# Will this change to a Trainium2 kernel pass its check?

The kernel runs 4 model parts in a row (eva02, gmlpl, whispd, pythia410) on the 8 cores of one Trainium2 chip. It is written with Tile and Bass and kept as a source tree under src/, which a build step joins into one file. The check builds it, runs it in the instruction-level simulator with the race detector on, and compares the outputs with a reference. The source before the change passes.

## The change

~~~diff
--- a/src/eva02/ffn.py
+++ b/src/eva02/ffn.py
@@ -6,12 +6,12 @@
 from src.eva02 import config as c
 class Gate:
     def __init__(self, env, s, p, k, w, pair_of, free=None):
-        self.env, self.s, self.p, self.w, self.pair_of, self.done = env, s, p, w, pair_of, {}
-        nc = env.nc
-        for i, pair in pair_of.items():
+        self.env, self.s, self.p, self.k, self.w, self.pair_of, self.done = env, s, p, k, w, pair_of, {}
+    def biases(self):
+        for pair in self.pair_of.values():
             for g in range(2):
-                nc.tensor.matmul(env.arena.pair(pair, c.FF)[:, g, :], lhsT=k.ones[:], rhs=p.bgu[:, g, :], start=True, stop=False)
-        s.keep(s.now("pe"), k.ones)
+                mm = self.env.nc.tensor.matmul(self.env.arena.pair(pair, c.FF)[:, g, :], lhsT=self.k.ones[:], rhs=self.p.bgu[:, g, :], start=True, stop=False)
+        self.s.keep(self.s.pe(mm), self.k.ones)
     def part(self, i, kt):
         nc, p, w = self.env.nc, self.p, self.w
         ps = self.env.arena.pair(self.pair_of[i], c.FF)
@@ -50,6 +50,7 @@
         self.env, self.p, self.k, self.w, self.pair, self.i = env, p, k, w, pair, w.n - 1
     def start(self, s):
         self.gate = Gate(self.env, s, self.p, self.k, self.w, {self.i: self.pair})
+        self.gate.biases()
         for kt in range(c.KT):
             self.gate.block(kt)
         prime(self.env, s, self.k, Act.Silu)
--- a/src/eva02/steps.py
+++ b/src/eva02/steps.py
@@ -79,10 +79,15 @@
     g = ffn.Gate(env, s, p, k, w, {i: pair_of[i] for i in slots})
     ready = None
     if 0 in slots:
-        ready = turn_slots(env, s, k, w.rows, w.ht, (4, 5, 6), p.cols2, "g_m", "b_m", (1, 3, 5), g.block, extra=extra)
+        def ahead():
+            g.biases()
+            if extra:
+                extra()
+        ready = turn_slots(env, s, k, w.rows, w.ht, (4, 5, 6), p.cols2, "g_m", "b_m", (1, 3, 5), g.block, extra=ahead)
         s.keep(ready[-3:], pairs[2], pairs[3])
         s.keep(ready, p.cols2.cols)
     else:
+        g.biases()
         for kt in range(c.KT):
             g.block(kt)
     for i in slots:
--- a/src/pythia410/attention.py
+++ b/src/pythia410/attention.py
@@ -53,17 +53,18 @@
     nc = env.nc
     ps = env.arena.bank(banks[0], 2 * c.B).rearrange("p (b h) -> p b h", h=2)
     new = env.arena.bank(banks[1], 2 * c.B)
+    wait(nc.tensor, new_ready)
+    t = s.pe(nc.tensor.matmul(new, lhsT=k.ones[:], rhs=p.pn[:], start=True, stop=True))
     wait(nc.tensor, ready)
     for b in range(c.B):
         part, at = divmod(b, c.SPLIT[0])
         mm = nc.tensor.matmul(ps[:, b, :], lhsT=p.vc[part][:, at, :], rhs=p.pt[:, b::c.B], start=True, stop=True)
-    wait(nc.tensor, new_ready)
-    t = s.pe(nc.tensor.matmul(new, lhsT=k.ones[:], rhs=p.pn[:], start=True, stop=True))
     wait(nc.vector, t)
     for h in range(2):
         rows = slice(64 * h, 64 * h + 64)
         u = s.dve(nc.vector.tensor_tensor(out=p.new[rows, :], in0=new[rows, h * c.B:(h + 1) * c.B], in1=p.vt[rows, :], op=Alu.mult))
-    wait(nc.vector, u)
+    t = s.pe(mm)
+    wait(nc.vector, t, u)
     for h in range(2):
         rows = slice(64 * h, 64 * h + 64)
         u = s.dve(nc.vector.tensor_tensor(out=p.mixt[rows, :], in0=ps[rows, :, h], in1=p.new[rows, :], op=Alu.add))
--- a/src/schedule.py
+++ b/src/schedule.py
@@ -40,8 +40,10 @@
     w.cols.clear(env)
     eload.first(env, e, stream)
     wload.mask(env, w)
+    wload.source(env, w, stream)
     eload.second(env, e, stream)
-    wload.source(env, w, stream)
+    wload.small(env, w, stream)
+    wload.attention_weights(env, w, stream)
     eva.project(env, k, e, pipe)
     Source(env, w, k, env.fill)
     eload.third(env, e, stream)
@@ -49,15 +51,16 @@
         eva.attend(env, pipe, 4, turn_over=True)
         m.scatter(ea.part[:], a=16)
     gload.win(env, g, stream, after=ea.land)
-    eva.columns(env, k, e.cols2, w.cols, warmers=5)
     k.select(env)
+    eva.attend(env, pipe, 2)
+    eva.columns(env, k, e.cols2, w.cols)
     with meet(env, "a", *[r[:] for r in ea.rows]) as m:
-        eva.attend(env, pipe, 3)
+        eva.attend(env, pipe, 1)
         eva.own_rows(env, k, e, pipe)
         for part in ea.xn:
             m.gather(part[:], SPREAD, a=16)
     gload.rows(env, g, stream, after=ea.rows[-1])
-    wload.attention_weights(env, w, stream)
+    gload.wout(env, g, stream)
     with meet(env, "b", eb.land[:]) as m:
         eva.attend(env, pipe)
         m.scatter(eb.part[:], a=16)
@@ -69,10 +72,10 @@
         eva.own_norm(env, k, e, "b", 2)
         m.gather(eb.xn[0][:], SPREAD, a=16)
     eva.pieces(env, 3, (7, 6, 0))
-    gload.wout(env, g, stream, after=eb.rows[0])
     with meet(env, "a", ea.land[:]) as m:
         eva.down(env, k, e, "a")
         m.scatter(ea.part[:], a=16)
+    wload.ffn_weights(env, w, stream, after=ea.land)
     eva.gate_and_seeds(env, k, e, 1)
     with meet(env, "a", *[r[:] for r in ga.rows], env.y0[0:2]) as m:
         eva.finish(env, k, e, "a", 1, OwnNorm(env, ga))
@@ -91,7 +94,6 @@
         m.gather(ga.st_rows[:], STATS)
     wenter.residual_rows(env, w)
     eva.store(env, ea)
-    wload.ffn_weights(env, w, stream)
     wload.output_weights(env, w, stream, "o", after=ga.st_all)
     pload.down(env, q, stream, 0)
     gmlp.project_main(env, k, g, "a")
@@ -130,17 +132,16 @@
         whisp.join(env, k, w, enter)
         m.gather(w.xn2[:], whisp.TO_ALL)
         m.gather(gb.st_rows[:], STATS)
-    with meet(env, "b", eb.land[:, 2:3, :]) as m:
-        m.scatter(eb.part[:, 2:3, :], a=16)
     pload.up(env, q, stream, after=w.xn)
     pload.values(env, q, stream, 1)
     pload.bias_rows(env, q, stream)
     gmlp.store(env, ga)
     eva.columns(env, k, q.cols)
     pythia.turn_keys(env, k, q, pcache.CHUNKS[:3], warmers=3)
-    with meet(env, "a", w.land[:, 0, :], w.y[:]) as m:
+    with meet(env, "a", w.land[:, 0, :], eb.land[:, 2:3, :], w.y[:]) as m:
         whisp.feed_forward(env, k, w, lambda s: pcache.clear(env, s, q))
         m.scatter(w.pd[:], whisp.TO_OWNERS, a=wc.OWN)
+        m.scatter(eb.part[:, 2:3, :], a=16)
         whisp.seed_finish(env, k, w)
         gmlp.norm_gate(env, k, g, "b")
         pythia.turn_keys(env, k, q, pcache.CHUNKS[3:], (4, 5), (0, 1, 2))
--- a/src/whispd/load.py
+++ b/src/whispd/load.py
@@ -6,8 +6,9 @@
     s = env.src
     stream.load(
         [(p.mem, p.mem[:], s("whispd_mem").rearrange("(i p) d -> p i d", p=128))],
-        [(p.wckv, p.wckv[:, :, i, :], by_k(env, n)) for i, n in enumerate(("ck", "cv"))],
-        p.cols.loads() + [(p.bv, p.bv[:, i, :], s("whispd_b_" + n).unsqueeze(0)) for i, n in enumerate(("v", "cv"))])
+        [(p.wckv, p.wckv[:, :, i, :], by_k(env, n)) for i, n in enumerate(("ck", "cv"))])
+def small(env, p, stream):
+    stream.load(p.cols.loads() + [(p.bv, p.bv[:, i, :], env.src("whispd_b_" + n).unsqueeze(0)) for i, n in enumerate(("v", "cv"))])
 def attention_weights(env, p, stream, after=None):
     s = env.src
     stream.load(
--- a/src/whispd/steps.py
+++ b/src/whispd/steps.py
@@ -57,7 +57,7 @@
         seed_rows(env, s, ps, [(k.ones[:, :c.OWN], p.brow[1]), (mine, p.hi), (mine, p.lo)])
         def beside():
             prime(env, s, k, Act.Gelu_apprx_tanh)
-            env.fill.put(s, 2, (7, 6))
+            env.fill.put(s, 1)
         u = cross_attention.weigh(env, s, p, 4, cross_attention.join(env, s, p, k, beside))
         ticks = back(env, s, ps, p.cmixt, p.wco, u)
         s.keep(ticks[-1], p.cmixt, p.wco, p.brow[1], p.hi, p.lo, k.own[c.OWN], k.ones)
~~~

## Review

The change moves loads, attend pieces, a collective and matmul orders across several files. What does the main schedule in src/schedule.py order around these moves, in its first 80 lines?

~~~text
$ cat -n src/schedule.py | sed -n '1,80p'
1	from concourse import mybir
2	from concourse.mybir import dt
3	from src.common.constants import Constants
4	from src.common.env import Env
5	from src.common.exchange import SPREAD, STATS, meet
6	from src.common.stream import Stream
7	from src.common.warm import Fill
8	from src.eva02 import config as ec
9	from src.eva02 import load as eload
10	from src.eva02 import steps as eva
11	from src.eva02.attention import Pipeline
12	from src.eva02.ffn import LastSlot, normalize
13	from src.eva02.pieces import Pieces as EvaPieces
14	from src.eva02.plan import Plan as EvaPlan
15	from src.gmlpl import config as gc
16	from src.gmlpl import load as gload
17	from src.gmlpl import steps as gmlp
18	from src.gmlpl.enter import OwnNorm
19	from src.gmlpl.output import own_rows
20	from src.gmlpl.pieces import Enter, Pieces as GmlpPieces
21	from src.gmlpl.plan import Plan as GmlpPlan
22	from src.pythia410 import cache as pcache
23	from src.pythia410 import config as pc
24	from src.pythia410 import load as pload
25	from src.pythia410 import steps as pythia
26	from src.pythia410.plan import Plan as PythiaPlan
27	from src.whispd import config as wc
28	from src.whispd import enter as wenter
29	from src.whispd import load as wload
30	from src.whispd import steps as whisp
31	from src.whispd.plan import Plan as WhispPlan
32	from src.whispd.source import Source
33	ZONES = (("const", 1792), ("front", 43520), ("main", 22528), ("wave_a", 33920), ("wave_b", 44288), ("side", 58496), ("link", 8192))
34	ORDERED = {mybir.EngineType.PE, mybir.EngineType.Activation, mybir.EngineType.DVE, mybir.EngineType.Pool}
35	TO_DRAM = "R (b a) d -> S b (R a) d"
36	def program(env, k, stream, e, g, w, q):
37	    ea, eb, ga, gb = e.w["a"], e.w["b"], g.w["a"], g.w["b"]
38	    pipe = Pipeline(env, e, k, 2)
39	    e.cols2.clear(env)
40	    w.cols.clear(env)
41	    eload.first(env, e, stream)
42	    wload.mask(env, w)
43	    eload.second(env, e, stream)
44	    wload.source(env, w, stream)
45	    eva.project(env, k, e, pipe)
46	    Source(env, w, k, env.fill)
47	    eload.third(env, e, stream)
48	    with meet(env, "a", ea.land[:]) as m:
49	        eva.attend(env, pipe, 4, turn_over=True)
50	        m.scatter(ea.part[:], a=16)
51	    gload.win(env, g, stream, after=ea.land)
52	    eva.columns(env, k, e.cols2, w.cols, warmers=5)
53	    k.select(env)
54	    with meet(env, "a", *[r[:] for r in ea.rows]) as m:
55	        eva.attend(env, pipe, 3)
56	        eva.own_rows(env, k, e, pipe)
57	        for part in ea.xn:
58	            m.gather(part[:], SPREAD, a=16)
59	    gload.rows(env, g, stream, after=ea.rows[-1])
60	    wload.attention_weights(env, w, stream)
61	    with meet(env, "b", eb.land[:]) as m:
62	        eva.attend(env, pipe)
63	        m.scatter(eb.part[:], a=16)
64	    with meet(env, "a", ea.st_all[:]) as m:
65	        eva.gate_and_sums(env, k, e, 2)
66	        m.gather(ea.st_rows[:], STATS)
67	    eva.low(env, e, "a")
68	    with meet(env, "b", eb.rows[0][:]) as m:
69	        eva.own_norm(env, k, e, "b", 2)
70	        m.gather(eb.xn[0][:], SPREAD, a=16)
71	    eva.pieces(env, 3, (7, 6, 0))
72	    gload.wout(env, g, stream, after=eb.rows[0])
73	    with meet(env, "a", ea.land[:]) as m:
74	        eva.down(env, k, e, "a")
75	        m.scatter(ea.part[:], a=16)
76	    eva.gate_and_seeds(env, k, e, 1)
77	    with meet(env, "a", *[r[:] for r in ga.rows], env.y0[0:2]) as m:
78	        eva.finish(env, k, e, "a", 1, OwnNorm(env, ga))
79	        for part in ga.xn:
80	            m.gather(part[:], SPREAD, a=16)
~~~

The first 80 lines show the eva rounds. What follows in lines 81 to 160, in particular the collective on eb.land and the ffn_weights load?

~~~text
$ cat -n src/schedule.py | sed -n '81,160p'
81	        m.gather(ea.out[:], TO_DRAM, a=16)
82	    last = LastSlot(env, e, k, eb, 0)
83	    with meet(env, "b", eb.st_all[:]) as m:
84	        eva.gate(env, k, e, "b", [1], (0, 2))
85	        eva.gate_last(env, last)
86	        gmlp.ahead(env, k, g)
87	        eva.finish_last(env, last)
88	        m.gather(eb.st_rows[:], STATS)
89	    with meet(env, "a", ga.st_all[:]) as m:
90	        gmlp.project_in(env, k, g, "a", main=False)
91	        m.gather(ga.st_rows[:], STATS)
92	    wenter.residual_rows(env, w)
93	    eva.store(env, ea)
94	    wload.ffn_weights(env, w, stream)
95	    wload.output_weights(env, w, stream, "o", after=ga.st_all)
96	    pload.down(env, q, stream, 0)
97	    gmlp.project_main(env, k, g, "a")
98	    eva.collect_hidden(env, k, e, "b")
99	    down = EvaPieces(env, e, k, eb)
100	    down.down(env.fill)
101	    with meet(env, "a", w.land[:, 0, :], ga.land[:], w.xb[:], env.y1[0:2], eb.land[:, 0:2, :], w.mg[:]) as m:
102	        gmlp.mix(env, k, g, lambda s: normalize(env, s, eb, None))
103	        m.scatter(g.part3[:], whisp.TO_OWNERS, a=wc.OWN)
104	        gmlp.partials(env, k, g)
105	        m.scatter(ga.part[:], a=16)
106	        whisp.enter_rows(env, k, w, g.bout, 1)
107	        m.gather(w.y1[:], whisp.TO_ALL)
108	        eva.pieces(env, 2, (7, 5))
109	        gmlp.finish(env, k, g, "a", ea.out, 1)
110	        m.gather(ga.out[:], TO_DRAM, a=16)
111	        whisp.self_norm(env, k, w)
112	        m.scatter(eb.part[:, 0:2, :], a=16)
113	        whisp.self_attend(env, k, w)
114	        pload.keys(env, q, stream, pcache.CHUNKS[:3], after=w.ht)
115	        m.gather(w.mix[:], STATS)
116	    down.rest(env.fill)
117	    enter = Enter(env, g, k, gb)
118	    with meet(env, "a", gb.rows[0][:], w.pays[:]) as m:
119	        norm = OwnNorm(env, gb)
120	        eva.finish(env, k, e, "b", 2, norm)
121	        whisp.cross_enter(env, k, w, lambda s: norm.apply(s, eb.out, None))
122	        m.gather(gb.xn[0][:], SPREAD, a=16)
123	        whisp.cross_attend(env, k, w)
124	        m.scatter(w.pay[:], "R (S a) n -> S a R n", a=wc.OWN)
125	    wload.output_weights(env, w, stream, "co", after=w.mixt)
126	    pload.keys(env, q, stream, pcache.CHUNKS[3:])
127	    pload.down(env, q, stream, 1)
128	    pload.attention_weights(env, q, stream, after=w.pays)
129	    with meet(env, "a", w.xn[:], gb.st_all[:]) as m:
130	        whisp.join(env, k, w, enter)
131	        m.gather(w.xn2[:], whisp.TO_ALL)
132	        m.gather(gb.st_rows[:], STATS)
133	    with meet(env, "b", eb.land[:, 2:3, :]) as m:
134	        m.scatter(eb.part[:, 2:3, :], a=16)
135	    pload.up(env, q, stream, after=w.xn)
136	    pload.values(env, q, stream, 1)
137	    pload.bias_rows(env, q, stream)
138	    gmlp.store(env, ga)
139	    eva.columns(env, k, q.cols)
140	    pythia.turn_keys(env, k, q, pcache.CHUNKS[:3], warmers=3)
141	    with meet(env, "a", w.land[:, 0, :], w.y[:]) as m:
142	        whisp.feed_forward(env, k, w, lambda s: pcache.clear(env, s, q))
143	        m.scatter(w.pd[:], whisp.TO_OWNERS, a=wc.OWN)
144	        whisp.seed_finish(env, k, w)
145	        gmlp.norm_gate(env, k, g, "b")
146	        pythia.turn_keys(env, k, q, pcache.CHUNKS[3:], (4, 5), (0, 1, 2))
147	        whisp.finish(env, k, w)
148	        m.gather(w.y2own[:], whisp.TO_ALL)
149	    pload.values(env, q, stream, 0, after=w.y)
150	    with meet(env, "b", env.y0[2:5]) as m:
151	        eva.finish_rest(env, k, e, 1)
152	        m.gather(eb.out[:], TO_DRAM, a=16)
153	    pcache.tables(env, q)
154	    GmlpPieces(env, g, k, gb).output(env.fill)
155	    eva.pieces(env, 3)
156	    with meet(env, "a", gb.land[:], q.land[:, 0, :], env.y1[2:4], q.y[:]) as m:
157	        pythia.tokens(env, k, q, w.y)
158	        eva.pieces(env, len(env.fill.left))
159	        m.scatter(gb.part[:], a=16)
160	        whisp.store(env, w)
~~~

Where are the eva tiles placed in src/eva02/plan.py?

~~~text
$ cat -n src/eva02/plan.py | sed -n '1,67p'
1	from src.common.arena import F32
2	from src.common.columns import Columns
3	from src.common.norm import NormBuffers, STATS
4	from src.eva02 import config as c
5	class Plan:
6	    def __init__(self, env, k):
7	        a, s = env.arena, env.src
8	        t = a["front"].take
9	        self.x = [t(f"e_x{i}", [128, c.D]) for i in range(c.SLOTS)]
10	        self.xn = [t(f"e_xn{i}", [128, c.D]) for i in range(c.SLOTS)]
11	        self.ht = t("e_ht", [128, c.KT, c.TOKENS])
12	        self.wk, self.wq, self.wv = (t(f"e_w{n}", [128, c.KT, c.COLS]) for n in "kqv")
13	        self.cs = t("e_cs", [128, 2, c.SLOTS, 32])
14	        self.csx = t("e_csx", [128, 2, c.SLOTS, 128])
15	        self.ga16 = t("e_ga16", [128, 2, c.KT])
16	        self.ga = t("e_ga", [128, 2, c.KT], F32)
17	        self.raw = t("e_rawk", [128, c.TOKENS])
18	        self.ln1 = [NormBuffers(a["front"], f"e_ln1_{i}", 128, c.D, k.power) for i in range(c.SLOTS)]
19	        self.turnsin = [t("e_turnsin0", [128, c.TOKENS])]
20	        a["front"].rewind()
21	        self.wgu = t("e_wgu", [128, c.KT, 2, c.FF])
22	        self.wdown = t("e_wdown", [c.FFW, c.FFK, c.D])
23	        t = a["main"].take
24	        self.brow = [None, t("e_brow1", [1, c.D])]
25	        self.bgu = t("e_bgu", [1, 2, c.FF])
26	        self.silu = [t(f"e_silu{i}", [128, c.FF]) for i in range(2)]
27	        vec = [(n, s("eva02_" + n), 128) for n in ("g_m", "b_m")] + [(n, s("eva02_" + n), c.FFW) for n in ("g_hid", "b_hid")]
28	        self.cols2 = Columns(env, a["main"], "e2", 6, vec)
29	        env.main_free = a["main"].at
30	        self.brow[0] = t("e_brow0", [1, c.D])
31	        self.cos = t("e_cos", [128, c.TOKENS])
32	        self.sin = t("e_sin", [128, c.TOKENS])
33	        self.rot = t("e_rot", [128, 128])
34	        self.turnsin.append(t("e_turnsin1", [128, 384]))
35	        self.bq8 = t("e_bq8", [128, 1], F32)
36	        self.kk = t("e_kk", [128, c.TOKENS])
37	        self.v = t("e_v", [128, c.SLOTS, c.COLS])
38	        self.neg = [t(f"e_neg{i}", [128, 1], F32) for i in range(2)]
39	        self.sum = [t(f"e_sum{i}", [128, 1], F32) for i in range(2)]
40	        self.p = [t(f"e_p{i}", [128, c.TOKENS]) for i in range(2)]
41	        self.pt = [t(f"e_pt{i}", [128, c.TOKENS]) for i in range(2)]
42	        self.wo = t("e_wo", [128, c.D])
43	        self.w = {w: Wave(env, a["wave_" + w], k, w) for w in c.WAVES}
44	        self.cols = Columns(env, a["main"], "e", 6, [(n, s("eva02_" + n), 128) for n in ("b_q", "b_k", "b_v")])
45	class Wave:
46	    def __init__(self, env, zone, k, w):
47	        t, n, own = zone.take, len(c.WAVES[w]), c.own_rows(w)
48	        self.name, self.slots, self.own, self.n = w, c.WAVES[w], own, n
49	        self.land = t(f"e_land_{w}", [128, n, c.D])
50	        parts, width = range(c.PARTS[w]), c.D // c.PARTS[w]
51	        self.rows = [t(f"e_rows{i}_{w}", [128, n, width]) for i in parts]
52	        self.ht = t(f"e_ht2_{w}", [128, c.KT, n * 128])
53	        self.part = t(f"e_part_{w}", [128, n, c.D])
54	        self.raw = t(f"e_raw_{w}", [128, n * 128])
55	        self.q = t(f"e_q_{w}", [128, n * 128])
56	        self.mixt = t(f"e_mixt_{w}", [128, n * 128])
57	        self.xo = t(f"e_xo_{w}", [own, c.D])
58	        self.x1 = t(f"e_x1_{w}", [own, c.D], F32)
59	        self.xn = [t(f"e_xn2{i}_{w}", [own, width]) for i in parts]
60	        self.ln = NormBuffers(zone, f"e_ln2_{w}", own, c.D, k.power)
61	        self.hid = t(f"e_hid_{w}", [128, n, c.FF])
62	        self.hst = t(f"e_hst_{w}", [128, n, STATS], F32)
63	        self.st_rows = t(f"e_str_{w}", [n * STATS, 128], F32)
64	        self.st_all = t(f"e_sta_{w}", [n * STATS, 8, 128], F32)
65	        self.mv = t(f"e_mv_{w}", [128, n, 2], F32)
66	        self.hidt = t(f"e_hidt_{w}", [c.FFW, c.FFK, n * 128])
67	        self.out = env.arena["link"].take(f"e_out_{w}", [own, c.D])
~~~

What do the eva steps in src/eva02/steps.py up to line 80 do with banks and ticks, and where do fill pieces and gates stand?

~~~text
$ cat -n src/eva02/steps.py | sed -n '1,80p'
1	from concourse.mybir import ActivationFunctionType as Act
2	from src.common import shared_stats
3	from src.common.rows import turn_slots
4	from src.common.section import Section, wait
5	from src.common.warm import prime, warm
6	from src.eva02 import config as c
7	from src.eva02 import ffn, front, own
8	def project(env, k, p, pipe):
9	    pairs, a = env.arena.pairs, env.arena
10	    w, wb = p.w["a"], p.w["b"]
11	    with Section(env, "eva_front") as s:
12	        warm(env, s, k, 12)
13	        tabs = front.Tables(env, s, p, k)
14	        normed = front.norm(env, s, p, {3: tabs.small})
15	        tabs.expand()
16	        ready = front.turn(env, s, p, k, normed, tabs)
17	        raw, qraw = front.keys_queries(env, s, p, w, ready)
18	        tabs.turn(ready)
19	        kr = front.Rotation(env, s, p, p.raw[:], p.kk[:], slice(0, c.TOKENS), a.pair(2, front.HALF), p.turnsin[0][:])
20	        qa = front.Rotation(env, s, p, w.raw[:], w.q[:], slice(0, 256), a.bank(3, 256), p.turnsin[1][:, :256])
21	        qb = front.Rotation(env, s, p, wb.raw[:], wb.q[:], slice(256, 640), a.bank(5, 384), p.turnsin[0][:, :384])
22	        qa.swap(qraw, ready)
23	        kr.swap(raw, ready)
24	        qbraw = front.queries(env, s, p, wb, 7, tabs.copied, None)
25	        kr.cosine(raw, tabs.done, on_pool=True)
26	        qa.cosine(qraw, tabs.done)
27	        qa.sine()
28	        kr.sine()
29	        qa.add()
30	        kr.add()
31	        pipe.use(s).begin([qa.done, kr.done], [raw, [qa.read, qraw]])
32	        qb.swap(qbraw, kr.read)
33	        vdone = front.values(env, s, p, [tabs.copied, qbraw], ready)
34	        qb.cosine(qbraw, tabs.done)
35	        qb.sine(kr.done)
36	        qb.add()
37	        s.keep(kr.done, p.raw, p.kk)
38	        s.keep(qa.done, w.raw, w.q)
39	        s.keep(qb.done, wb.raw, wb.q)
40	        s.keep(s.now("pe"), p.ht, p.wk, p.wq, p.wv, p.rot, k.ident)
41	        s.keep(vdone, p.v, pairs[3], pairs[4])
42	        s.keep(raw, pairs[0])
43	        s.keep([qa.read, qraw], pairs[1])
44	        s.keep([kr.read, qb.read], pairs[2])
45	        s.keep(qb.done, *p.turnsin, p.cos, p.sin, p.cols.cols)
46	        s.keep(vdone, p.cols.cols, p.bq8)
47	def columns(env, k, *sets, warmers=0):
48	    with Section(env, "columns") as s:
49	        for cols in sets:
50	            t = cols.turn(env, k.ident, s)
51	            s.keep(t, cols.cols, *env.arena.homes([cols.bank]))
52	        s.used[7] = t
53	        warm(env, s, k, warmers)
54	def pieces(env, n, banks=(7, 6)):
55	    if n:
56	        with Section(env, "pieces") as s:
57	            env.fill.put(s, n, banks)
58	def attend(env, pipe, rounds=None, turn_over=False):
59	    with Section(env, "eva_attend") as s:
60	        pipe.use(s)
61	        pipe.run(rounds) if rounds else pipe.finish()
62	        if turn_over:
63	            pipe.turn_over()
64	def own_rows(env, k, p, pipe):
65	    pair = pipe.take()[0]
66	    with Section(env, "eva_own_a") as s:
67	        own.seed_attention(env, s, p, k, p.w["a"], pair)
68	        ticks = own.sum_attention(env, s, k, p.w["a"], pair)
69	        own.norm_attention(env, s, k, p.w["a"], pair, ticks, pipe.use(s))
70	def own_norm(env, k, p, wave, pair):
71	    with Section(env, f"eva_own_{wave}") as s:
72	        own.norm_attention(env, s, k, p.w[wave], pair, [None, None])
73	def low(env, p, wave):
74	    with Section(env, f"eva_low_{wave}") as s:
75	        own.low(env, s, p.w[wave])
76	def gate_slots(env, s, k, p, w, slots, pair_of=(0, 1, 0), extra=None, beside=None):
77	    pairs = env.arena.pairs
78	    prime(env, s, k, Act.Silu)
79	    g = ffn.Gate(env, s, p, k, w, {i: pair_of[i] for i in slots})
80	    ready = None
~~~

The front zone is rewound before e_wgu is placed. columns uses the bank in cols.bank after attend(2). What do the rest of the Pipeline, its finish and turn_over do, so that a split 2 plus 1 equals 3?

~~~text
$ cat -n src/eva02/attention.py | sed -n '76,145p'
76	        mix = self.env.arena.bank(6, 128)
77	        wait(nc.tensor, self.copied.get(u), self.mixed.get(u // 2 - 1), self.s.used.get(6))
78	        for j in range(c.SLOTS):
79	            mm = nc.tensor.matmul(mix[rows, :], lhsT=p.v[:, j, rows], rhs=p.pt[u % 2][:, j * 128:(j + 1) * 128], start=j == 0, stop=j == c.SLOTS - 1)
80	        t = self.valued[u] = self.s.pe(mm)
81	        self.s.keep(t, p.v, p.pt[u % 2], self.env.arena.pairs[3])
82	        if h == 1:
83	            wait(nc.scalar, t)
84	            t = self.mixed[u // 2] = self.s.act(nc.scalar.activation(out=w.mixt[:, slot * 128:(slot + 1) * 128], in_=mix, func=Act.Identity, bias=p.cols("b_v")))
85	            self.s.keep(t, w.mixt, p.cols.cols, self.env.arena.pairs[3])
86	            for half in range(2):
87	                self.rows.append(lambda s, bank, half=half: self.out(s, bank, w, slot, half, u // 2))
88	            if w.name == "a" or self.last:
89	                self.urge_rows()
90	    def urge_rows(self):
91	        while self.rows:
92	            self.env.fill.urge(self.rows.pop(0))
93	    def out(self, s, bank, w, slot, half, i):
94	        nc, p, ps, cols = self.nc, self.p, self.env.arena.bank(bank), slice(half * 512, half * 512 + 512)
95	        wait(nc.tensor, self.mixed.get(i) if s is self.s else None)
96	        t = s.pe(nc.tensor.matmul(ps, lhsT=w.mixt[:, slot * 128:(slot + 1) * 128], rhs=p.wo[:, cols], start=True, stop=True))
97	        yield
98	        on_dve = bank % 2 == 0
99	        wait(nc.vector if on_dve else nc.scalar, t)
100	        u = s.dve(nc.vector.tensor_copy(w.part[:, slot, cols], ps)) if on_dve else s.act(nc.scalar.copy(w.part[:, slot, cols], ps))
101	        s.keep(t, w.mixt, p.wo)
102	        s.keep(u, w.part)
103	        return u
104	    def begin(self, ready, freed):
105	        self.freed = freed
106	        wait(self.nc.tensor, ready)
107	        for u in range(2):
108	            self.scores(u)
109	        for u in range(2):
110	            self.maximum(u)
111	            self.exponential(u)
112	        self.ahead = True
113	    def run(self, rounds):
114	        for _ in range(rounds):
115	            r = self.round
116	            if r + 1 < self.n and not self.ahead:
117	                self.maximum(r + 1)
118	                self.exponential(r + 1)
119	            self.round, self.ahead = r + 1, False
120	            if r + 2 < self.n:
121	                self.scores(r + 2)
122	            self.env.fill.put(self.s) or warm(self.env, self.s, self.k, self.warmers)
123	            if r < self.n:
124	                self.normalize(r)
125	                self.transpose(r)
126	            if 0 <= r - 1 < self.n:
127	                self.copy(r - 1)
128	                self.values(r - 1)
129	    def turn_over(self):
130	        r, self.round = self.round, self.round + 1
131	        self.env.fill.put(self.s)
132	        self.copy(r - 1)
133	        self.values(r - 1)
134	        self.maximum(r + 1)
135	        self.scores(r + 2)
136	        self.env.fill.put(self.s, 2, (7, 6))
137	        warm(self.env, self.s, self.k, 4)
138	        self.exponential(r + 1)
139	        self.normalize(r)
140	        self.transpose(r)
141	    def finish(self):
142	        self.last = True
143	        self.urge_rows()
144	        self.run(self.n + 1 - self.round)
145	        self.env.fill.put(self.s, len(self.env.fill.first), (7, 6, 1, 0))
~~~

When 0 is in slots, the gate change moves the bias matmuls into the extra hook of turn_slots. When does src/common/rows.py call the extra hook relative to the first call of block?

~~~text
$ cat -n src/common/rows.py | sed -n '1,28p'
1	from concourse.mybir import AluOpType as Alu
2	from concourse.mybir import ActivationFunctionType as Act
3	from src.common.section import wait
4	def turn_slots(env, s, k, rows, dst, banks, cols, gain, bias, on_act, follow, lag=2, extra=None, free=None):
5	    nc, n, kts, width = env.nc, rows[0].shape[1], dst.shape[1], rows[0].shape[2]
6	    ready = []
7	    for kt in range(kts):
8	        ps = env.arena.bank16(banks[kt % len(banks)], n * 128)
9	        wait(nc.tensor, free if kt < len(banks) else ready[kt - len(banks)])
10	        for b in range(n):
11	            part, at = divmod(kt * 128, width)
12	            tr = nc.tensor.transpose(ps[:, b * 128:(b + 1) * 128], rows[part][:, b, at:at + 128], k.ident[:])
13	        t = s.pe(tr)
14	        if kt == lag and extra:
15	            extra()
16	        if kt >= lag:
17	            follow(kt - lag, ready[kt - lag])
18	        g, o = cols(gain, kt), cols(bias, kt)
19	        if kt in on_act:
20	            wait(nc.scalar, t)
21	            ready.append(s.act(nc.scalar.activation(out=dst[:, kt, :], in_=ps, func=Act.Identity, scale=g, bias=o)))
22	        else:
23	            wait(nc.vector, t)
24	            ready.append(s.dve(nc.vector.tensor_scalar(out=dst[:, kt, :], in0=ps, scalar1=g, scalar2=o, op0=Alu.mult, op1=Alu.add)))
25	    s.keep(t, *rows, k.ident)
26	    for kt in range(kts - lag, kts):
27	        follow(kt, ready[kt])
28	    return ready
~~~

The Source pieces are added after eva.project, as before the change. What do the source pieces in src/whispd/source.py read and write, and how many are there?

~~~text
$ cat -n src/whispd/source.py | sed -n '1,51p'
1	from concourse.mybir import ActivationFunctionType as Act
2	from src.common.section import wait
3	from src.whispd import config as c
4	class Source:
5	    def __init__(self, env, p, k, fill):
6	        self.env, self.nc, self.p, self.k = env, env.nc, p, k
7	        for kt in range(c.KT):
8	            fill.add(lambda s, bank, kt=kt: self.turn(s, bank, kt))
9	        for g, halves in ((0, (0,)), (0, (1,)), (1, (0, 1))):
10	            fill.add(lambda s, bank, g=g, halves=halves: self.keys(s, bank, g, halves), needs=halves == (0,))
11	        for i in range(c.ST):
12	            fill.add(lambda s, bank, i=i: self.values(s, bank, i))
13	    def turn(self, s, bank, kt):
14	        nc, p = self.nc, self.p
15	        ps = self.env.arena.bank16(bank, c.SRC)
16	        for i in range(c.ST):
17	            tr = nc.tensor.transpose(ps[:, i * 128:(i + 1) * 128], p.mem[:, i, kt * 128:(kt + 1) * 128], self.k.ident[:])
18	        t = s.pe(tr)
19	        yield
20	        wait(nc.scalar, t)
21	        u = s.act(nc.scalar.copy(p.memt[:, kt, :], ps))
22	        s.keep(t, p.mem, self.k.ident)
23	        s.keep(u, p.memt)
24	        return u
25	    def keys(self, s, bank, g, halves):
26	        nc, p, (x, m) = self.nc, self.p, c.GROUPS[g]
27	        ps = [self.env.arena.bank(bank, 384)[64 * i:64 * i + m] for i in range(len(halves))]
28	        for kt in range(c.KT):
29	            for i, h in enumerate(halves):
30	                mm = nc.tensor.matmul(ps[i], lhsT=p.wckv[:, kt, 0, x:x + m], rhs=p.memt[:, kt, h * 384:(h + 1) * 384], start=kt == 0, stop=kt == c.KT - 1)
31	        t = s.pe(mm)
32	        yield
33	        wait(nc.scalar, t)
34	        for i, h in enumerate(halves):
35	            u = s.act(nc.scalar.activation(out=p.ckt[g][:, h * 384:(h + 1) * 384], in_=ps[i], func=Act.Identity, bias=p.cols(f"b_ck{g}")))
36	        s.keep(t, p.wckv, p.memt)
37	        s.keep(u, p.ckt[g], p.cols.cols)
38	        return u
39	    def values(self, s, bank, i):
40	        nc, p = self.nc, self.p
41	        ps = self.env.arena.bank(bank, c.COLS)
42	        nc.tensor.matmul(ps, lhsT=self.k.ones[:], rhs=p.bv[:, 1, :], start=True, stop=False)
43	        for kt in range(c.KT):
44	            mm = nc.tensor.matmul(ps, lhsT=p.memt[:, kt, i * 128:(i + 1) * 128], rhs=p.wckv[:, kt, 1, :], start=False, stop=kt == c.KT - 1)
45	        t = s.pe(mm)
46	        yield
47	        wait(nc.scalar, t)
48	        u = s.act(nc.scalar.copy(p.cv[:, i, :], ps))
49	        s.keep(t, p.memt, p.wckv, self.k.ones, p.bv)
50	        s.keep(u, p.cv)
51	        return u
~~~

The pipeline lines show bank 6 is complete after attend(2), since values(4) and values(5) close slot 0 of wave b. The scatter of eb.part slot 2 now stands after pload.up, pload.values(1) and pcache.clear. Do pythia tiles lie on eb.part or on eb.land?

~~~text
$ cat -n src/pythia410/plan.py | sed -n '1,62p'
1	from src.common.arena import F32
2	from src.common.columns import Columns
3	from src.common.norm import NormBuffers
4	from src.pythia410 import config as c
5	class Plan:
6	    def __init__(self, env, k):
7	        a, s = env.arena, env.src
8	        zone = a["wave_a"]
9	        zone.rewind()
10	        self.kt = zone.take("p_kt", [128, c.B, c.KEYS])
11	        self.kc = [zone.take(f"p_kc{i}", [128, c.CHUNK, c.COLS]) for i in range(c.B // c.CHUNK)]
12	        assert zone.at <= env.block_diagonal
13	        zone.rewind(env.block_diagonal)
14	        self.qd = zone.take("p_qd", [128, c.B, 2 * c.B])
15	        a["front"].rewind()
16	        self.vc = [a["front"].take(f"p_vc{i}", [128, n, c.COLS]) for i, n in enumerate(c.SPLIT)]
17	        self.wdown = [None, a["front"].take("p_wdown1", [128, c.FK, c.D // 2])]
18	        assert a["front"].at <= env.gmlp_weights
19	        a["front"].rewind(env.gmlp_positions[0])
20	        self.wdown[0] = a["front"].take("p_wdown0", [128, c.FK, c.D // 2])
21	        assert a["front"].at <= env.gmlp_positions[1]
22	        zone = a["side"]
23	        zone.rewind()
24	        t = zone.take
25	        self.wqkv = t("p_wqkv", [128, c.KT, 3, c.COLS])
26	        self.wo = t("p_wo", [128, c.D])
27	        self.bqkv = t("p_bqkv", [1, 3, c.COLS])
28	        self.cs = t("p_cs", [c.B, 2, c.ROT])
29	        self.tab = t("p_tab", [c.B, 2, 4, c.ROT])
30	        self.ha = t("p_ha", [128, c.KT, c.B])
31	        self.hm = t("p_hm", [128, c.KT, c.B])
32	        vec = [(n, s("pythia410_" + n), 128) for n in ("g_a", "b_a", "g_m", "b_m", "b_up")]
33	        self.cols = Columns(env, zone, "p", 6, vec)
34	        assert zone.at <= env.whisp_kept
35	        zone.rewind(env.whisp_source[0])
36	        self.brow = [t(f"p_brow{i}", [1, c.D]) for i in range(2)]
37	        assert zone.at <= env.whisp_source[1]
38	        zone.rewind(env.whisp_outputs)
39	        self.wup = t("p_wup", [128, c.KT, c.FF])
40	        self.hid = t("p_hid", [128, c.FK, c.B])
41	        zone = a["main"]
42	        zone.rewind(env.main_free)
43	        t = zone.take
44	        self.part = t("p_part", [c.B, c.D])
45	        self.land = t("p_land", [c.B, 1, c.D])
46	        assert zone.at <= env.whisp_y[0]
47	        zone.rewind(env.whisp_y[1])
48	        self.x = t("p_x", [c.B, c.D])
49	        self.xn = t("p_xn", [c.B, c.D])
50	        self.ln = NormBuffers(zone, "p_ln", c.B, c.D, k.power)
51	        self.rt = t("p_rt", [c.B, 4, 4, c.ROT], F32)
52	        self.qkv = t("p_qkv", [c.B, 3, c.COLS])
53	        self.vt = t("p_vt", [128, c.B])
54	        self.neg = t("p_neg", [2 * c.B, 1], F32)
55	        self.sum = t("p_sum", [2 * c.B, 1], F32)
56	        self.p = t("p_p", [2 * c.B, c.KEYS])
57	        self.pt = t("p_pt", [128, 2 * c.B])
58	        self.pn = t("p_pn", [1, 2 * c.B])
59	        self.new = t("p_new", [128, c.B], F32)
60	        self.mixt = t("p_mixt", [128, c.B])
61	        self.yown = t("p_yown", [c.OWN, c.D])
62	        self.y = t("p_y", [c.B, c.D])
~~~

Pythia tiles lie in wave_a, side, front and main, with none in wave_b. put(s, 2) becomes put(s, 1) in whispd. What do the eva pieces write, and how many do down and rest add?

~~~text
$ cat -n src/eva02/pieces.py | sed -n '1,39p'
1	from concourse.mybir import ActivationFunctionType as Act
2	from src.common.section import wait
3	from src.eva02 import config as c
4	class Pieces:
5	    def __init__(self, env, p, k, w):
6	        self.env, self.nc, self.p, self.k, self.w = env, env.nc, p, k, w
7	    def down(self, fill):
8	        for j in range(c.FFK):
9	            fill.add(lambda s, bank, j=j: self.turn_hidden(s, bank, j))
10	        for i in range(self.w.n - 1):
11	            for h in range(2):
12	                fill.add(lambda s, bank, i=i, h=h: self.down_half(s, bank, i, h), needs=i + h == 0)
13	    def rest(self, fill):
14	        for h in range(2):
15	            fill.add(lambda s, bank, h=h: self.down_half(s, bank, self.w.n - 1, h))
16	    def turn_hidden(self, s, bank, j):
17	        nc, p, w = self.nc, self.p, self.w
18	        ps = self.env.arena.bank16(bank, w.n * 128, c.FFW)
19	        for i in range(w.n):
20	            tr = nc.tensor.transpose(ps[:, i * 128:(i + 1) * 128], w.hid[:, i, j * c.FFW:(j + 1) * c.FFW], self.k.ident[:])
21	        t = s.pe(tr)
22	        yield
23	        wait(nc.scalar, t)
24	        u = s.act(nc.scalar.activation(out=w.hidt[:, j, :], in_=ps, func=Act.Identity, scale=p.cols2("g_hid", j), bias=p.cols2("b_hid", j)))
25	        s.keep(t, w.hid, self.k.ident)
26	        s.keep(u, w.hidt, p.cols2.cols)
27	        return u
28	    def down_half(self, s, bank, i, h):
29	        nc, p, w, cols = self.nc, self.p, self.w, slice(h * 512, (h + 1) * 512)
30	        ps = self.env.arena.bank(bank)
31	        for j in range(c.FFK):
32	            mm = nc.tensor.matmul(ps, lhsT=w.hidt[:, j, i * 128:(i + 1) * 128], rhs=p.wdown[:, j, cols], start=j == 0, stop=j == c.FFK - 1)
33	        t = s.pe(mm)
34	        yield
35	        wait(nc.scalar, t)
36	        u = s.act(nc.scalar.copy(w.part[:, i, cols], ps))
37	        s.keep(t, w.hidt, p.wdown)
38	        s.keep(u, w.part)
39	        return u
~~~

The scatter of eb.part slot 2 needs both rest pieces issued first. Which steps of src/whispd/steps.py put pieces before the scatter?

~~~text
$ cat -n src/whispd/steps.py | sed -n '14,93p'
14	        enter.own_rows(env, s, p, k, bias, pair)
15	def self_norm(env, k, p):
16	    with Section(env, "whisp_norm") as s:
17	        t = row_norm(env, s, [p.ln[0]], [(p.xb[:], p.xn[:], None)], c.EPS)
18	        s.keep(t, p.xb, p.xn)
19	        env.fill.put(s, len(env.fill.left), (7, 5))
20	def self_attend(env, k, p):
21	    with Section(env, "whisp_self") as s:
22	        ready = turn(env, s, p, k, p.xn, p.ht, (4, 6), "g_a", "b_a", None)
23	        warm(env, s, k, 2)
24	        s.keep(ready, p.xn)
25	        prime(env, s, k, Act.Exp)
26	        got = self_attention.project(env, s, p, k, ready)
27	        self_attention.attend(env, s, p, k, *got)
28	def cross_enter(env, k, p, beside):
29	    with Section(env, "whisp_cross_in") as s:
30	        seed_rows(env, s, Halves(env.arena, 0, c.T, 384), [(k.ones[:, :c.T], p.brow[0]), (k.ident[:c.T, :c.T], p.xb)])
31	        warm(env, s, k, 3)
32	        s.keep(self_attention.turn_mix(env, s, p, k, 5), p.mixt)
33	        s.keep(s.now("pe"), p.brow[0], p.xb, k.ones, env.arena.pairs[0])
34	        beside(s)
35	def cross_attend(env, k, p):
36	    a = env.arena
37	    with Section(env, "whisp_cross") as s:
38	        ps = Halves(a, 0, c.T, 384)
39	        ticks = back(env, s, ps, p.mixt, p.wo, None)
40	        s.keep(ticks[-1], p.mixt, p.wo)
41	        t = norm_sum(env, s, p.ln[1], ps, ticks, p.hi, p.xn)
42	        env.fill.put(s, 2, (7, 5))
43	        ready = turn(env, s, p, k, p.xn, p.ht, (4, 6), "g_c", "b_c", t)
44	        low = low_part(env, s, ps, p.hi, p.lo)
45	        s.keep(ready, p.xn)
46	        prime(env, s, k, Act.Exp)
47	        qs, = heads_t(env, s, p, p.ht, ready, (p.q, p.wcq, (2, 3), "b_cq", 0.125, None))
48	        s.keep(s.now("pe"), p.wcq, p.ht)
49	        cross_attention.attend(env, s, p, k, [qs, low, ready])
50	def join(env, k, p, other):
51	    a = env.arena
52	    with Section(env, "whisp_join") as s:
53	        prime(env, s, k, Act.Exp)
54	        env.fill.put(s, 2, (7, 6))
55	        ps = Halves(a, 0, c.OWN, 384)
56	        mine = k.own[c.OWN][:]
57	        seed_rows(env, s, ps, [(k.ones[:, :c.OWN], p.brow[1]), (mine, p.hi), (mine, p.lo)])
58	        def beside():
59	            prime(env, s, k, Act.Gelu_apprx_tanh)
60	            env.fill.put(s, 2, (7, 6))
61	        u = cross_attention.weigh(env, s, p, 4, cross_attention.join(env, s, p, k, beside))
62	        ticks = back(env, s, ps, p.cmixt, p.wco, u)
63	        s.keep(ticks[-1], p.cmixt, p.wco, p.brow[1], p.hi, p.lo, k.own[c.OWN], k.ones)
64	        t = norm_sum(env, s, p.ln[2], ps, ticks, p.oh, p.xn2)
65	        env.fill.put(s, len(env.fill.left), (6, 7))
66	        low = low_part(env, s, ps, p.oh, p.ol)
67	        other.out(s, 5, other.stats(s))
68	        s.keep(t, p.xn2)
69	        s.keep(low, a.pairs[0])
70	def feed_forward(env, k, p, beside):
71	    with Section(env, "whisp_ffn") as s:
72	        ready = turn(env, s, p, k, p.xn, p.ht, (4, 6), "g_m", "b_m", None)
73	        beside(s)
74	        warm(env, s, k, 3)
75	        s.keep(s.now("pe"), p.xn)
76	        prime(env, s, k, Act.Gelu_apprx_tanh)
77	        hid = ffn.up(env, s, p, (0, 1, 2), ready)
78	        warm(env, s, k, 2)
79	        ffn.down_partial(env, s, p, 2, hid, ready)
80	        s.keep(hid, env.arena.pairs[0], env.arena.pairs[1])
81	def seed_finish(env, k, p):
82	    with Section(env, "whisp_seed") as s:
83	        eye = k.ident[:c.OWN, :c.OWN]
84	        t = seed_rows(env, s, Halves(env.arena, 0, c.OWN, 384), [(k.ones[:, :c.OWN], p.brow[2]), (eye, p.oh), (eye, p.ol)])
85	        s.keep(t, p.oh, p.ol, p.brow[2], k.ident, k.ones, env.arena.pairs[0])
86	def finish(env, k, p):
87	    with Section(env, "whisp_out") as s:
88	        ps = Halves(env.arena, 0, c.OWN, 384)
89	        ticks = add_rows(env, s, k, ps, p.land, 1, c.OWN)
90	        s.keep(ticks[-1], p.land, k.picks[c.OWN][0])
91	        copy_halves(env, s, ps, ticks, p.y2own)
92	def store(env, p):
93	    env.nc.sync.dma_start(out=env.outs[2][:, :], in_=p.y[:])
~~~

In src/whispd/steps.py line 65 drains every piece and line 42 takes the two rest pieces first, so slot 2 is complete. In pythia attention the product with p.pn moves before the wait on ready. Which earlier reader of its bank was ordered by ready?

~~~text
$ cat -n src/pythia410/attention.py | sed -n '1,72p'
1	from concourse.mybir import AluOpType as Alu
2	from concourse.mybir import ActivationFunctionType as Act
3	from src.common.env import AX
4	from src.common.section import wait
5	from src.pythia410 import config as c
6	def place(env, s, p, k, bank, ready, free=None):
7	    nc = env.nc
8	    ps = env.arena.bank16(bank, 3 * c.B).rearrange("p (a b) -> p a b", a=3)
9	    wait(nc.tensor, ready, free)
10	    for i in range(3):
11	        tr = nc.tensor.transpose(ps[:, i, :], p.qkv[:, i, :], k.ident[:c.B, :c.B])
12	    t = s.pe(tr)
13	    flat, step = p.qd[:].rearrange("p b n -> p (b n)"), 2 * c.B + 1
14	    wait(nc.vector, t)
15	    for h in range(2):
16	        rows = slice(64 * h, 64 * h + 64)
17	        s.dve(nc.vector.tensor_copy(flat[rows, h * c.B:h * c.B + (c.B - 1) * step + 1:step], ps[rows, 0, :]))
18	    u = s.dve(nc.vector.tensor_copy(p.kt[:, :, c.PAST], ps[:, 1, :]))
19	    wait(nc.scalar, u)
20	    v = s.act(nc.scalar.copy(p.vt[:], ps[:, 2, :]))
21	    s.keep(t, p.qkv, k.ident)
22	    s.keep(u, p.qd, p.kt)
23	    s.keep(v, p.vt, *env.arena.homes([bank]))
24	def weights(env, s, p, k, banks, ready, beside, free=None):
25	    nc, n = env.nc, 2 * c.B
26	    ps = env.arena.bank(banks[0], c.KEYS, n)
27	    wait(nc.tensor, ready, free)
28	    for b in range(c.B):
29	        mm = nc.tensor.matmul(ps, lhsT=p.qd[:, b, :], rhs=p.kt[:, b, :], start=b == 0, stop=b == c.B - 1)
30	    t = s.pe(mm)
31	    s.keep(t, p.qd, p.kt)
32	    wait(nc.vector, t)
33	    wait(nc.scalar, s.dve(nc.vector.tensor_reduce(out=p.neg[:], in_=ps, axis=AX.X, op=Alu.max, negate=True)))
34	    e = s.act(nc.scalar.activation(out=p.p[:], in_=ps, func=Act.Exp, bias=p.neg[:], accum_out=p.sum[:]))
35	    s.keep(e, p.neg, *env.arena.homes(banks[:1]))
36	    wait(nc.vector, e)
37	    wait(nc.vector, s.dve(nc.vector.reciprocal(p.sum[:], p.sum[:])))
38	    u = s.dve(nc.vector.tensor_scalar(out=p.p[:], in0=p.p[:], scalar1=p.sum[:], scalar2=None, op0=Alu.mult))
39	    beside()
40	    pt, pn = env.arena.bank16(banks[1], n), env.arena.bank16(banks[2], n, 1)
41	    wait(nc.tensor, u)
42	    t0 = s.pe(nc.tensor.transpose(pt, p.p[:, 0:c.PAST], k.ident[:n, :n]))
43	    t1 = s.pe(nc.tensor.transpose(pn, p.p[:, c.PAST:c.KEYS], k.ident[:n, :n]))
44	    wait(nc.vector, t0)
45	    x = s.dve(nc.vector.tensor_copy(p.pt[:], pt))
46	    wait(nc.scalar, t1)
47	    y = s.act(nc.scalar.copy(p.pn[:], pn))
48	    s.keep(t1, p.p, k.ident)
49	    s.keep(x, p.sum, *env.arena.homes(banks[1:2]))
50	    s.keep(y, *env.arena.homes(banks[2:3]))
51	    return x, y
52	def values(env, s, p, k, banks, ready, new_ready):
53	    nc = env.nc
54	    ps = env.arena.bank(banks[0], 2 * c.B).rearrange("p (b h) -> p b h", h=2)
55	    new = env.arena.bank(banks[1], 2 * c.B)
56	    wait(nc.tensor, ready)
57	    for b in range(c.B):
58	        part, at = divmod(b, c.SPLIT[0])
59	        mm = nc.tensor.matmul(ps[:, b, :], lhsT=p.vc[part][:, at, :], rhs=p.pt[:, b::c.B], start=True, stop=True)
60	    wait(nc.tensor, new_ready)
61	    t = s.pe(nc.tensor.matmul(new, lhsT=k.ones[:], rhs=p.pn[:], start=True, stop=True))
62	    wait(nc.vector, t)
63	    for h in range(2):
64	        rows = slice(64 * h, 64 * h + 64)
65	        u = s.dve(nc.vector.tensor_tensor(out=p.new[rows, :], in0=new[rows, h * c.B:(h + 1) * c.B], in1=p.vt[rows, :], op=Alu.mult))
66	    wait(nc.vector, u)
67	    for h in range(2):
68	        rows = slice(64 * h, 64 * h + 64)
69	        u = s.dve(nc.vector.tensor_tensor(out=p.mixt[rows, :], in0=ps[rows, :, h], in1=p.new[rows, :], op=Alu.add))
70	    s.keep(t, *p.vc, p.pt, p.pn, k.ones)
71	    s.keep(u, p.vt, p.new, *env.arena.homes(banks))
72	    return u
~~~

In values the product with p.pn now runs after new_ready but before ready, and weights returns x on the DVE after reading banks[1] and y on ACT after reading banks[2]. Which banks and which ready ticks does the caller give, and does the new product land on a bank that x still reads?

~~~text
$ cat -n src/pythia410/steps.py | sed -n '1,36p'
1	from concourse.mybir import ActivationFunctionType as Act
2	from src.common.section import Section
3	from src.common.warm import prime, warm
4	from src.pythia410 import attention, cache, output, project
5	def turn_keys(env, k, p, chunks, banks=(4, 6), on_act=(1,), warmers=0):
6	    with Section(env, f"pythia_keys_{chunks[0]}") as s:
7	        cache.turn_keys(env, s, p, k, chunks, banks, on_act)
8	        warm(env, s, k, warmers)
9	def tokens(env, k, p, y, idle=0):
10	    with Section(env, "pythia_in") as s:
11	        warm(env, s, k, idle)
12	        u = project.enter(env, s, p, k, y, 0)
13	        env.fill.put(s, 3, (7, 5, 3)) or warm(env, s, k, 8)
14	        prime(env, s, k, Act.Gelu_apprx_tanh)
15	        ha, hm = project.activations(env, s, p, k, (4, 6), u)
16	        env.fill.put(s, len(env.fill.left))
17	        t = project.qkv(env, s, p, k, 2, ha)
18	        up = output.up(env, s, p, 3, hm)
19	        got = project.rotate(env, s, p, 2, t)
20	        output.gelu(env, s, p, 3, up)
21	        attention.place(env, s, p, k, 6, got, [ha, hm])
22	        prime(env, s, k, Act.Exp)
23	def attend(env, k, p, beside):
24	    with Section(env, "pythia_attend") as s:
25	        output.down(env, s, p, 0, 0, None)
26	        x, y = attention.weights(env, s, p, k, (5, 6, 2), None, lambda: output.down(env, s, p, 0, 1, None))
27	        t = attention.values(env, s, p, k, (4, 5), x, y)
28	        last = beside(s)
29	        output.attention(env, s, p, 0, t)
30	        last()
31	def finish(env, k, p, idle=0):
32	    with Section(env, "pythia_out") as s:
33	        warm(env, s, k, idle)
34	        output.finish(env, s, p, k, 1)
35	def store(env, p):
36	    env.nc.sync.dma_start(out=env.outs[3][:, :], in_=p.y[:])
~~~

The caller gives banks 5, 6 and 2 to weights and banks 4 and 5 to values, so the earlier product lands on the score bank 5, not on bank 6 that x reads. Enter in src/gmlpl/pieces.py, the signature of gload.wout and the reuse of load semaphores stayed unread; these are weighed as open. Does the check pass on the changed kernel?

## Verdict

1. The change delays gate biases, reorders the pythia products, moves loads and columns, and puts the slot 2 scatter into a later meet.
2. Pythia: bank 5 was read by Exp; the PE wait on u (attention.py 36-41) follows that read. new_ready covers p.pn. The DVE now waits for the last product before it reads bank 4.
3. Gate: the hook runs before the first follow (rows.py 14-17), so start=True still precedes accumulation; pairs 0 and 1 are apart from banks 4, 5, 6.
4. The e2 columns use bank 6. After attend(2), values(4) and values(5) have closed their slot on bank 6. Source has put T0 to T4 of its turns, so no keys piece reads w.cols before it is turned.
5. Slot 2: line 42 of whispd/steps.py puts both rest pieces and line 65 drains the others before the scatter. Pythia tiles are outside wave_b. norm_gate stays behind the scatter.
6. Open: Enter's pieces with one fewer in beside, k.select, the default of gload.wout, and load semaphore reuse. Semaphore reuse weighs most; it likely holds. Outcome: passes.

Forecast: passes.

## The check

~~~text
tile_stack_eva02_gmlpl_whispd_pythia410.py: 50 modules, 2749 lines
Relative error of output 0 in the simulator: 5.331e-03
Relative error of output 1 in the simulator: 6.434e-03
Relative error of output 2 in the simulator: 7.832e-03
Relative error of output 3 in the simulator: 8.294e-03
1 passed
~~~

## What the pass rests on

The changed kernel passed, with relative errors from 5.331e-03 to 8.294e-03. The new product now goes ahead of the 48 cache products in values of src/pythia410/attention.py, so its tick no longer covers them. Does the run fail when the DVE waits only for u before it reads bank 4?

In values of src/pythia410/attention.py, the changed kernel marks the last cache product with t = s.pe(mm), and the DVE waits for t and u before the add that reads bank 4 and writes p.mixt. The earlier tick of the new product stands ahead of these products in the PE order, so it says nothing of them. With t taken out of this wait, the add can read bank 4 while the PE still writes it, which should be a data race.

~~~diff
--- a/src/pythia410/attention.py
+++ b/src/pythia410/attention.py
@@ -64,7 +64,7 @@
         rows = slice(64 * h, 64 * h + 64)
         u = s.dve(nc.vector.tensor_tensor(out=p.new[rows, :], in0=new[rows, h * c.B:(h + 1) * c.B], in1=p.vt[rows, :], op=Alu.mult))
     t = s.pe(mm)
-    wait(nc.vector, t, u)
+    wait(nc.vector, u)
     for h in range(2):
         rows = slice(64 * h, 64 * h + 64)
         u = s.dve(nc.vector.tensor_tensor(out=p.mixt[rows, :], in0=ps[rows, :, h], in1=p.new[rows, :], op=Alu.add))
~~~

The build should succeed, and the run should likely report a PSUM bank conflict between a PE matmul that writes bank 4 and the DVE tensor_tensor that reads it for p.mixt.

~~~text
tile_stack_eva02_gmlpl_whispd_pythia410.py: 50 modules, 2749 lines
E   concourse.bass_interp.WorkerRaceCondition: Worker process crashed during simulation: 1 (exit code 1), 2 (exit code 1), 3 (exit code 1), 4 (exit code 1), 5 (exit code 1), 6 (exit code 1), 7 (exit code 1), 8 (exit code 1)
E   Worker 1 raised bass_rust.PsumBankConflict: PSUM bank conflict (core 0): DVE READ(banks2) and the earlier PE WRITE(banks2) both use PSUM bank 4, partitions 0-31, and nothing orders them: the earlier instruction is PE instruction #1266 and engine DVE is only synchronized with PE instructions through #1218. Two engines may not access one 2048-byte PSUM bank within the same 32-partition quadrant at the same time, reads included and whether or not their bytes overlap (here partitions 0-127 on PE and 0-63 on DVE): the bank is one single-ported RAM per partition and the hardware does not arbitrate. On trn2 the NEFF runs to completion and NRT reports TRAINIUM_NC_ERROR_TYPE_PSUM_COLLISION (NRT_EXEC_COMPLETED_WITH_ERR, code 1004), a colliding read can return corrupted data and a colliding Activation or DVE write is mostly dropped; measured for every pairing of a PE write, an Activation read or write and a DVE read or write in one block, clean across quadrants and across banks. Order the two with a semaphore wait, or put them on different banks. (neuron-cc's scheduler fences such pairs, in
E   Prior Instruction I-3441 :  PE Matmult out=[dt.float32@banks2_set+94:[[1024, 128], [1, 2]]] in=[dt.bfloat16@timed_kernel/p_pt_358_set+47:[[96, 128], [48, 2]], dt.bfloat16@timed_kernel/p_vc1_330_set+1408:[[1536, 128], [1, 128]]] start_tensor_calc=True stop_tensor_calc=True tile_size=(128, 128) tile_position=(0, 0)  update:S[line_pe]++1 layer=timed_kernel
E   Current Instruction I-3446 : DVE TensorTensor wait:S[line_dve]>=272 out=[dt.bfloat16@timed_kernel/p_mixt_361_set:[[48, 64], [1, 48]]] in=[dt.float32@banks2_set:[[1024, 64], [2, 48]], dt.float32@timed_kernel/p_new_360_set:[[48, 64], [1, 48]]] op=AluOpType.add  update:S[line_dve]++1 layer=timed_kernel
E   Prior WRITE AP: PhysicalAccessPattern(ap=[[1024, 128], [1, 2]], offset=94, dtype=dt.float32, dynamic_ap_info=None, memref='banks2', memsetref='banks2_set', shape_register=None, bass_ap=None)
E   Current READ AP: PhysicalAccessPattern(ap=[[1024, 64], [2, 48]], offset=0, dtype=dt.float32, dynamic_ap_info=None, memref='banks2', memsetref='banks2_set', shape_register=None, bass_ap=None)
E   Prior Instruction Traceback:
E     File "test_sim_stack_eva02_gmlpl_whispd_pythia410.py", line 1161, in test_tile_stack_eva02_gmlpl_whispd_pythia410
E       _rtest()
E     File "test_sim_stack_eva02_gmlpl_whispd_pythia410.py", line 867, in test_tile_stack_eva02_gmlpl_whispd_pythia410
E       _ret = tile_stack_eva02_gmlpl_whispd_pythia410_kernel(tc, ins, outs)
E     File "src/main.py:9, in tile_stack_eva02_gmlpl_whispd_pythia410_kernel
E       schedule__run(tc, ins, outs)
E     File "src/schedule.py:182, in schedule__run
E       schedule__program(env, k, stream, e, g, w, q)
E     File "src/schedule.py:163, in schedule__program
E       pythia410_steps__attend(env, k, q, lambda s: gmlpl_output__own_rows(env, s, g, k, gb, eb.out, 1))
E     File "src/pythia410/steps.py:27, in pythia410_steps__attend
E       t = pythia410_attention__values(env, s, p, k, (4, 5), x, y)
E     File "src/pythia410/attention.py:61, in pythia410_attention__values
E       mm = nc.tensor.matmul(ps[:, b, :], lhsT=p.vc[part][:, at, :], rhs=p.pt[:, b::pythia410_config__B], start=True, stop=True)
E   Current Instruction Traceback:
E     File "test_sim_stack_eva02_gmlpl_whispd_pythia410.py", line 1161, in test_tile_stack_eva02_gmlpl_whispd_pythia410
E       _rtest()
E     File "test_sim_stack_eva02_gmlpl_whispd_pythia410.py", line 867, in test_tile_stack_eva02_gmlpl_whispd_pythia410
E       _ret = tile_stack_eva02_gmlpl_whispd_pythia410_kernel(tc, ins, outs)
E     File "src/main.py:9, in tile_stack_eva02_gmlpl_whispd_pythia410_kernel
E       schedule__run(tc, ins, outs)
E     File "src/schedule.py:182, in schedule__run
E       schedule__program(env, k, stream, e, g, w, q)
E     File "src/schedule.py:163, in schedule__program
E       pythia410_steps__attend(env, k, q, lambda s: gmlpl_output__own_rows(env, s, g, k, gb, eb.out, 1))
E     File "src/pythia410/steps.py:27, in pythia410_steps__attend
E       t = pythia410_attention__values(env, s, p, k, (4, 5), x, y)
E     File "src/pythia410/attention.py:70, in pythia410_attention__values
E       u = s.dve(nc.vector.tensor_tensor(out=p.mixt[rows, :], in0=ps[rows, :, h], in1=p.new[rows, :], op=pythia410_attention__Alu.add))
E   (The other workers' errors are in this exception's `raised`, and on stderr.)
1 failed
~~~

## Why

In values of src/pythia410/attention.py, the changed kernel issues the product with p.pn ahead of the cache products, marks the last cache product with t = s.pe(mm), and lets the DVE wait for t and u before the add into p.mixt reads bank 4. That version passed. With t taken out of this wait, worker 1 raised PsumBankConflict on banks2, bank 4, between PE instruction #1266, a cache product, and that add, with the DVE synchronized with PE only through #1218. The runs do not isolate the other moves. In these versions, the add held where the DVE had waited for a PE tick marked on the last cache product or on a product issued after it, and failed where its latest PE tick came from a product issued before them.

Read before the verdict: src/schedule.py:1-80, src/schedule.py:81-160, src/eva02/plan.py:1-67, src/eva02/steps.py:1-80, src/eva02/attention.py:76-145, src/common/rows.py:1-28, src/whispd/source.py:1-51, src/pythia410/plan.py:1-62, src/eva02/pieces.py:1-39, src/whispd/steps.py:14-93, src/pythia410/attention.py:1-72, src/pythia410/steps.py:1-36.
